# Will this change to a Trainium2 kernel pass its check?

The kernel runs 3 model parts in a row (pythia410, gru, glmedge) on the 8 cores of one Trainium2 chip. It is written with Tile and Bass and kept as a source tree under src/, which a build step joins into one file. The check builds it, runs it in the instruction-level simulator with the race detector on, and compares the outputs with a reference. The source before the change passes.

## The change

~~~diff
--- a/src/pythia410/attend.py
+++ b/src/pythia410/attend.py
@@ -13,30 +13,28 @@
             pairs.append((bank, pe.mark(pe.eng.matmul(bank.f32(n), m.qk[rows, h, ts], m.qk[rows, 2 + h, c * 512:c * 512 + n], start=True, stop=True))))
         for h, (bank, a) in enumerate(pairs):
             s, out = bank.f32(n), m.mx[:, j, h, c:c + 1]
-            dve.wait(a, m.nm_free[j], k.rest, before[h])
+            dve.wait(a, m.nm_free[j], m.nm_clear, k.rest, before[h])
             if c == 0 and not last:
                 b = dve.mark(dve.eng.tensor_reduce(out, s, axis=AX.X, op=ALU.max, negate=True))
             else:
                 first = m.mx[:, j, h, c - 1:c] if c else -FAR
                 mask = k.wide[:, 512 - n:512] if last else k.wide[:, 0:1].to_broadcast([P, n])
-                b = dve.mark(dve.eng.tensor_tensor_reduce(s, s, mask, -1.0, first, op0=ALU.add, op1=ALU.min, accum_out=m.nm[:, j, h:h + 1] if last else out))
+                b = dve.mark(dve.eng.tensor_tensor_reduce(s, s, mask, -1.0, first, op0=ALU.add, op1=ALU.min, accum_out=m.nm[:, j, 64 * (1 - h):64 * (1 - h) + 1] if last else out))
             bank.free = (b,)
             before[h] = m.nm_in[t] = b
         yield 0.03 + n * 0.0005
 def shift(L, m, k, ring, t):
     pe, dve, j, ts = L.pe, L.dve, t % 2, slice(t * P, (t + 1) * P)
     bank = ring.take(pe)
-    pe.wait(m.nm_in[t])
-    rows = [slice(64, 65), slice(0, 1)]
-    for h in range(2):
-        ins = turn(pe, bank.bf16(BF16, P)[rows[h], :], m.nm[:, j, h:h + 1], k.ident)
-    m.nm_free[j] = a = pe.mark(ins)
+    pe.wait(m.nm_in[t], m.nm_clear)
+    out = bank.bf16(BF16, P)[0:65, :]
+    m.nm_free[j] = a = pe.mark(turn(pe, out, m.nm[:, j, :], k.ident))
     dve.wait(a)
     for h in range(2):
-        ins = dve.eng.tensor_copy(m.qk[rows[h], h, ts], bank.bf16(BF16, P)[rows[h], :])
+        ins = dve.eng.tensor_copy(m.qk[0:1, 1, ts] if h else m.qk[64:65, 0, ts], out[0:1, :] if h else out[64:65, :])
     m.nm_in[t] = dve.mark(ins)
     bank.free = (m.nm_in[t],)
-    yield 0.14
+    yield 0.07
 def weights(L, m, k, ring, t):
     pe, act, ts = L.pe, L.act, slice(t * P, (t + 1) * P)
     for h in range(2):
@@ -45,7 +43,7 @@
             jn = min(4, t + 1 - j0)
             bank = ring.take(pe)
             s = bank.f32(jn, P)
-            pe.wait(m.nm_in[t], m.pick_in, k.rest)
+            pe.wait(m.nm_in[t], m.zeros_in, k.rest)
             for j in range(j0, j0 + jn):
                 ins = pe.eng.matmul(s[:, j - j0, :], m.qk[:, 2 + h, j * P:(j + 1) * P], m.qk[:, h, ts], start=True, stop=(j != t))
                 if j == t:
--- a/src/pythia410/loads.py
+++ b/src/pythia410/loads.py
@@ -1,7 +1,7 @@
 from src.common.names import P, bass
 from src.pythia410.config import CH
 def vectors(m, stream, i, part):
-    cols = ((("g_a", 0, 8), ("b_a", 8, 8)), (("g_m", 16, 8), ("b_m", 24, 8), ("b_up", 32, 4), ("b_o", 36, 1), ("b_down", 37, 1)))[part]
+    cols = ((("g_a", 0, 8), ("b_a", 8, 8)), (("g_m", 16, 8), ("b_m", 24, 8), ("b_up", 32, 4)), (("b_o", 36, 1), ("b_down", 37, 1)))[part]
     m.vec_in[part] = [stream.load(m.vecb[:, at:at + n], i[name].rearrange("(p k) -> p k", p=P)) for name, at, n in cols]
 def biases(m, stream, i):
     m.brow_in = [stream.load(m.brow[:, a, :], i[k].rearrange("(o p) -> o p", o=1)) for a, k in enumerate(("b_q", "b_k", "b_v"))]
--- a/src/pythia410/plan.py
+++ b/src/pythia410/plan.py
@@ -8,10 +8,10 @@
             ("vecb", (P, 38), BF16), ("vec", (P, 38), F32), ("cs", (P, 2, 8, NT), BF16), ("st", (P, 3, 2, 6), F32), ("mv", (P, 3, 2), F32), ("rs", (P, 3), F32),
             ("fr", (P, 2, 4, 16), F32), ("m4", (P, 2, 4, 4, 8), F32), ("qb", (P, 2, 4, 64), BF16),
             ("wdn", (P, 4, D), BF16), ("wo", (P, D), BF16), ("qk", (P, 4, T), BF16), ("va", (P, NT, 2, 65), BF16),
-            ("mx", (P, 2, 2, 4), F32), ("idle", (P, 1), F32), ("nm", (P, 2, 2), BF16), ("xs", (P, CHUNKS - 1, KT, 32), BF16, (0, 4)), ("pT", (P, 4, NT, P), BF16, (1, 5)), ("rc", (P, 2, 2), F32),
+            ("mx", (P, 2, 2, 4), F32), ("idle", (P, 1), F32), ("nm", (P, 2, 65), BF16), ("xs", (P, CHUNKS - 1, KT, 32), BF16, (0, 4)), ("pT", (P, 4, NT, P), BF16, (1, 5)), ("rc", (P, 2, 2), F32),
             ("mix", (P, 2, 2, 64), BF16), ("mixT", (P, 2, CH), BF16), ("hid", (P, 2, 4, CH), BF16),
             ("part", (P, CORES, CH), BF16, (1, 5)), ("recv", (P, CORES, CH), BF16),
-            ("xc", (P, NT, P), BF16), ("y0T", (P, CH), BF16), ("odd", (P, 4, P), BF16), ("rowsT", (P, 2, P), BF16),
+            ("xc", (P, NT, P), BF16), ("sum", (P, 4, P), F32), ("y0T", (P, CH), BF16), ("odd", (P, 4, P), BF16), ("rowsT", (P, 2, P), BF16),
             ("xg", (P, CORES, 512), BF16)]
 def place(arena, at):
     f, mid = arena.table("p", front(), at, (0, 4))
@@ -23,6 +23,6 @@
     m.xh_in, m.xh_done, m.x_in, m.xs_in, m.land_in, m.xT_in, m.xT_done, m.vec_in = {}, {}, {}, {}, {}, {0: [None] * 2}, {}, {}
     m.qb_free, m.qk_in, m.v_in, m.nm_in, m.nm_free, m.pT_in, m.pT_free = [None] * 2, {}, {}, {}, [None] * 2, {}, [None] * 4
     m.mix_free, m.mixT_in, m.mixT_free, m.hid_in, m.hid_free = [None] * 2, {}, [None] * 2, {}, [None] * 2
-    m.part_in, m.part_sent, m.mix_in, m.recv_in, m.y_read, m.rows_sent, m.xg_in = {}, [None] * 2, {}, {}, None, (), {}
+    m.part_in, m.part_sent, m.mix_in, m.recv_in, m.y_read, m.rows_sent, m.xg_in, m.sum_free = {}, [None] * 2, {}, {}, None, (), {}, None
     return m, mid, end
 
--- a/src/pythia410/prepare.py
+++ b/src/pythia410/prepare.py
@@ -3,20 +3,18 @@
 from src.common.pe import chain, turn
 from src.pythia410.config import KT, NT, T
 def zeros(L, m, k):
-    act = L.act
-    act.wait(k.rest)
+    pool = L.pool
     for i in range(4):
-        rows = slice(0, 64) if i % 2 else slice(64, P)
-        ins = act.eng.copy(m.qk[rows, i, :], k.wide[rows, 0:1].to_broadcast([64, T]))
-    m.zeros_in = act.mark(ins)
+        ins = pool.eng.memset(m.qk[0:64, i, :] if i % 2 else m.qk[64:P, i, :], 0.0)
+    pool.wait(pool.mark(ins))
+    for h in range(2):
+        ins = pool.eng.memset(m.qk[0:1, 3, :] if h else m.qk[64:65, 2, :], 1.0)
+    m.zeros_in = m.pick_in = pool.mark(ins)
 def constants(L, m, k):
+    m.nm_clear = L.pool.mark(L.pool.eng.memset(m.nm[:], 0.0))
     m.ones_in = L.pool.mark(L.pool.eng.memset(m.va[:, :, :, 64:65], 1.0))
-    L.act.wait(k.ready, m.zeros_in)
+    L.act.wait(k.ready)
     k.wide_in = L.act.mark(L.act.eng.copy(k.ident32[:], k.ident[:]))
-    for h in range(2):
-        row = slice(0, 1) if h else slice(64, 65)
-        ins = L.act.eng.copy(m.qk[row, 2 + h, :], k.ones[row, 0:1].to_broadcast([1, T]))
-    m.pick_in = L.act.mark(ins)
 def angles(L, m, k, ring):
     pe, dve = L.pe, L.dve
     bank = ring.take(pe)
@@ -45,7 +43,7 @@
 def up(L, m, ring):
     pe, dve = L.pe, L.dve
     dve.wait(*m.vec_in[1])
-    ready = dve.mark(dve.eng.tensor_copy(m.vec[:, 16:38], m.vecb[:, 16:38]))
+    ready = dve.mark(dve.eng.tensor_copy(m.vec[:, 16:36], m.vecb[:, 16:36]))
     bank = ring.take(pe)
     pe.wait(*m.vec_in[1], *m.wup_in)
     out = bank.f32(4)
@@ -54,7 +52,8 @@
     a = pe.mark(ins)
     dve.wait(a, ready)
     b = dve.mark(dve.eng.tensor_tensor(m.bup[:], out, m.vec[:, 32:36], op=ALU.add))
-    dve.eng.tensor_tensor(m.bout[:], m.vec[:, 36:37], m.vec[:, 37:38], op=ALU.add)
     bank.free = (b,)
     m.wup_ready = fold(L, [m.wup[:, j, :] for j in range(KT)], m.vec[:, 16:16 + KT], a, ready, act=2)
+    dve.wait(*m.vec_in[2])
+    dve.mark(dve.eng.tensor_tensor(m.bout[:], m.vecb[:, 36:37], m.vecb[:, 37:38], op=ALU.add))
 
--- a/src/pythia410/qkv.py
+++ b/src/pythia410/qkv.py
@@ -26,8 +26,8 @@
         for i in range(2):
             ins = turn(pe, tq[:, i, :], m.qb[:, j, 2 * i:2 * i + 2, :].rearrange("p h e -> p (h e)"), k.ident)
         m.qb_free[j] = b = pe.mark(ins)
-        act.wait(b, m.zeros_in)
-        dve.wait(b, m.zeros_in)
+        act.wait(b)
+        dve.wait(b)
         m.qk_in[t] = (act.mark(act.eng.copy(m.qk[0:64, 0:4:2, ts], tq[0:64])), dve.mark(dve.eng.tensor_copy(m.qk[64:P, 1:4:2, ts], tq[64:P])))
         bank.free = m.qk_in[t]
         yield 0.13
--- a/src/pythia410/total.py
+++ b/src/pythia410/total.py
@@ -1,25 +1,27 @@
-from src.common.names import ACT, ALU, BF16, CORES, P
-from src.common.pe import chain, turn
+from src.common.names import ALU, BF16, P
+from src.common.pe import turn
 def total(L, m, k, ring, X, Q, c, y0d):
-    pe, act, dve = L.pe, L.act, L.dve
+    pe, act, dve, pool = L.pe, L.act, L.dve, L.pool
     for j in range(2):
         t, ts = 2 * c + j, slice(j * P, (j + 1) * P)
         bank = ring.take(pe)
         s = bank.f32(P)
         pe.wait(m.xc_in)
-        pe.eng.matmul(s, m.xc[:, t, :], k.ident[:], start=True, stop=False)
-        pe.wait(m.recv_in[c][j])
-        a = pe.mark(chain(pe, s, [(k.ident[:], m.recv[:, i, ts]) for i in range(CORES)], first=False))
+        a = pe.mark(pe.eng.matmul(s, m.xc[:, t, :], k.ident[:], start=True, stop=True))
+        pool.wait(m.recv_in[c][j], m.sum_free)
+        b = pool.mark(pool.eng.tensor_tensor(m.sum[:], m.recv[:, 0:4, ts], m.recv[:, 4:8, ts], op=ALU.add))
+        for n in (2, 1):
+            pool.wait(b)
+            b = pool.mark(pool.eng.tensor_tensor(m.sum[:, 0:n], m.sum[:, 0:n], m.sum[:, n:2 * n], op=ALU.add))
+        dve.wait(a, b)
+        add = lambda out, cut: dve.mark(dve.eng.scalar_tensor_tensor(out, m.sum[:, 0, cut], m.bout[:], s[:, cut], op0=ALU.add, op1=ALU.add))
         if c < 4:
-            odd = slice(j * P // 2, (j + 1) * P // 2)
-            dve.wait(a)
-            o = dve.mark(dve.eng.tensor_scalar(m.odd[:, c, odd], s[:, 1:P:2], m.bout[:], None, op0=ALU.add))
-            m.xg_in[t], _ = X.odd.gather(m.xg[:, :, t * P // 2:(t + 1) * P // 2], m.odd[:, c, odd], "R p t -> S p R t", o)
-            act.wait(o)
-        act.wait(a, m.y_read)
-        y = act.mark(act.eng.activation(m.y0T[:, ts], s, ACT.Identity, bias=m.bout[:]))
+            o = add(m.odd[:, c, j * P // 2:(j + 1) * P // 2], slice(1, P, 2))
+            m.xg_in[t], _ = X.odd.gather(m.xg[:, :, t * P // 2:(t + 1) * P // 2], m.odd[:, c, j * P // 2:(j + 1) * P // 2], "R p t -> S p R t", o)
+        dve.wait(m.y_read)
+        y = m.sum_free = add(m.y0T[:, ts], slice(0, P))
         bank.free = (y,)
-        yield 0.6
+        yield 0.1
     bank = ring.take(pe)
     pe.wait(y)
     out = bank.bf16(BF16, 2, P)
--- a/src/schedule.py
+++ b/src/schedule.py
@@ -26,15 +26,15 @@
 def begin(w):
     L, S, Q, k, p, ring = w.L, w.S, w.Q, w.k, w.p, w.ring
     loads.own_tokens(p, S, w.pi, w.pid)
+    loads.vectors(p, S, w.pi, 1)
     loads.up_weights(p, S, w.pi)
-    loads.vectors(p, S, w.pi, 1)
+    loads.vectors(p, S, w.pi, 2)
     table(L, p, k)
     p.warmed = warm(L, ring, 3, p.xin[:, 1, 0:128], p.xin[:, 1, 0:512], *p.x_in[1])
     norm(L, p, k, 0)
     prepare.angles(L, p, k, ring)
     consts.rest(L, k)
     first(L, p, k, ring, 0)
-    prepare.zeros(L, p, k)
 def prepares(w):
     L, k, p, ring = w.L, w.k, w.p, w.ring
     prepare.qkv(L, p, k, ring)
@@ -42,6 +42,8 @@
     prepare.constants(L, p, k)
     yield 0.0
     prepare.up(L, p, ring)
+    yield 0.0
+    prepare.zeros(L, p, k)
     yield 0.0
 def others(w):
     L, k, v, g, e = w.L, w.k, w.v, w.g, w.e
@@ -142,7 +144,7 @@
     e_loads.out_weights(e, S, w.ei, p.xT_done[4])
     yield 0.0
 ORDER = (
-    ("L NPNPN FF N TP FF VV UU BB UU A O L BBBB T X",
+    ("L NPNPN FF N TPP FF VV UU BB UU A O L BBBB T X",
      "FF O BBBB UU B FF UU A XL BBBBBBBBBT",
      "VV O F BB F C BBBB UU FF BBBB C B UU A C LL BBBB G B GG BBBB",
      "X VVVV F B C B F M GGG C BBBBBBBB FF 0 T UU BBBB CO L B G BVB GG BVB 0 BVBBVBB",
@@ -151,7 +153,7 @@
      "G GG E 2 U C FF KK LL V C 1 U V 1 U V E U A B C 2 V G GG",
      "BBB EEE 2 BBB 1 V 2 KK LL 2 V EEEE G B GG 3 BBBBBB E KK L BB E BB 2 B E BB E 4 3 BB E E 3 BB 3 E 3 BB E E B 4 4 C 4 4"),
     ("CC EEE 3",),
-    ("W 4",),
+    ("4",),
 )
 def parts(w):
     chains = dict(P=prepares(w), N=norms(w.L, w.p, w.k, w.ring), F=fronts(w), V=maxima(w), U=ups(w), X=spreads(w), B=backs(w), C=close(w), T=late_sends(w), O=others(w), G=gru_steps(w), W=fillers(w), A=tables(w),
~~~

## Review

Nothing has been printed yet beyond the change itself. Which files does src/ contain, so that the semaphores and the schedule order can be opened?

~~~text
$ wc -l src/*
    1 src/NAME
  206 src/build.py
   23 src/common/arena.py
   38 src/common/banks.py
   19 src/common/consts.py
   25 src/common/exchange.py
   13 src/common/fold.py
   30 src/common/lanes.py
    9 src/common/names.py
   23 src/common/norms.py
    7 src/common/pe.py
   29 src/common/point.py
   30 src/common/sections.py
   20 src/common/stream.py
   26 src/common/vectors.py
    4 src/common/weave.py
   73 src/glmedge/attend.py
    7 src/glmedge/config.py
   20 src/glmedge/loads.py
   28 src/glmedge/output.py
   24 src/glmedge/plan.py
   38 src/glmedge/prepare.py
   50 src/glmedge/project.py
    8 src/gru/config.py
   15 src/gru/loads.py
   82 src/gru/mlp.py
   17 src/gru/plan.py
   33 src/gru/prepare.py
   37 src/gru/steps.py
   87 src/main.py
   88 src/pythia410/attend.py
   12 src/pythia410/config.py
   25 src/pythia410/down.py
   57 src/pythia410/ln.py
   23 src/pythia410/loads.py
   27 src/pythia410/plan.py
   59 src/pythia410/prepare.py
   33 src/pythia410/qkv.py
   12 src/pythia410/rope.py
   34 src/pythia410/total.py
   16 src/pythia410/up.py
  164 src/schedule.py
 1572 total
~~~

The last result listed the files, among them src/schedule.py with 164 lines and the pythia410 folder. In what order does src/schedule.py start the loads, zeros, constants and up parts?

~~~text
$ cat -n src/schedule.py | sed -n '1,80p'
1	from src.common import consts
2	from src.common.weave import play
3	from src.glmedge import attend as e_attend
4	from src.glmedge import loads as e_loads
5	from src.glmedge import prepare as e_prepare
6	from src.glmedge import project as e_project
7	from src.glmedge.output import output
8	from src.gru import loads as g_loads
9	from src.gru import mlp as g_mlp
10	from src.gru import prepare as g_prepare
11	from src.gru import steps
12	from src.gru.config import GROUPS
13	from src.pythia410 import attend, loads, prepare
14	from src.pythia410.down import down
15	from src.pythia410.ln import first, norm, norms, send, spread, warm
16	from src.pythia410.qkv import qkv
17	from src.pythia410.total import total
18	from src.pythia410.up import table, up
19	def first_loads(w):
20	    p, S, Q = w.p, w.S, w.Q
21	    loads.angles(p, S, w.pi)
22	    loads.vectors(p, S, w.pi, 0)
23	    loads.biases(p, S, w.pi)
24	    loads.first_tokens(p, Q, w.pi)
25	    loads.qkv_weights(p, Q, w.pi)
26	def begin(w):
27	    L, S, Q, k, p, ring = w.L, w.S, w.Q, w.k, w.p, w.ring
28	    loads.own_tokens(p, S, w.pi, w.pid)
29	    loads.up_weights(p, S, w.pi)
30	    loads.vectors(p, S, w.pi, 1)
31	    table(L, p, k)
32	    p.warmed = warm(L, ring, 3, p.xin[:, 1, 0:128], p.xin[:, 1, 0:512], *p.x_in[1])
33	    norm(L, p, k, 0)
34	    prepare.angles(L, p, k, ring)
35	    consts.rest(L, k)
36	    first(L, p, k, ring, 0)
37	    prepare.zeros(L, p, k)
38	def prepares(w):
39	    L, k, p, ring = w.L, w.k, w.p, w.ring
40	    prepare.qkv(L, p, k, ring)
41	    yield 0.0
42	    prepare.constants(L, p, k)
43	    yield 0.0
44	    prepare.up(L, p, ring)
45	    yield 0.0
46	def others(w):
47	    L, k, v, g, e = w.L, w.k, w.v, w.g, w.e
48	    g_loads.vectors(v, w.S, w.gi, w.pid)
49	    e_loads.vectors(v, w.S, w.ei)
50	    yield 0.0
51	    e_prepare.tables(L, e)
52	    e_loads.angles(e, w.S, w.ei)
53	    yield 0.0
54	    v.turn(L, w.ring.take(L.pe), k.ident, k.ready)
55	    yield from g_prepare.state(L, g, v, k, w.ring)
56	    yield from e_prepare.rotation(L, e, k)
57	def fronts(w):
58	    for c in range(5):
59	        yield from qkv(w.L, w.p, w.k, w.ring, c)
60	def maxima(w):
61	    for t in range(10):
62	        yield from attend.peaks(w.L, w.p, w.k, w.ring, t)
63	def spreads(w):
64	    for c in range(1, 5):
65	        yield from spread(w.L, w.p, c)
66	def ups(w):
67	    for c in range(5):
68	        yield from up(w.L, w.p, w.k, w.ring, c)
69	def tables(w):
70	    while True:
71	        table(w.L, w.p, w.k)
72	        yield 0.0
73	def fillers(w):
74	    while True:
75	        warm(w.L, w.ring, 2, w.k.ident[:], w.k.wide[:], w.k.rest)
76	        yield 0.5
77	def backs(w):
78	    L, p, k, ring = w.L, w.p, w.k, w.ring
79	    for c in range(5):
80	        front = [(f, t) for f in (attend.shift, attend.weights) for t in (2 * c, 2 * c + 1)]
~~~

Of the second half of src/schedule.py only the parts in the diff are printed yet. How do the lines from 81 on order the parts, and what is the chain W, whose letter the change takes out of ORDER?

~~~text
$ cat -n src/schedule.py | sed -n '81,160p'
81	        for f, t in sorted(front, key=lambda x: x[1]) if c == 4 else front:
82	            yield from f(L, p, k, ring, t)
83	        for t in (2 * c, 2 * c + 1):
84	            yield from attend.mix(L, p, k, ring, t)
85	        yield from attend.turn_mix(L, p, k, ring, c)
86	        yield from down(L, p, ring, w.X, c)
87	def late_sends(w):
88	    for c in range(1, 5):
89	        send(w.p, w.X, c, w.p.land_in.get(c - 1), *(w.p.recv_in[0] if c == 4 else ()))
90	        yield 0.0
91	def close(w):
92	    for c in range(5):
93	        yield from total(w.L, w.p, w.k, w.ring, w.X, w.Q, c, w.y0d)
94	def gru_steps(w):
95	    for s in range(8):
96	        yield from steps.drive(w.L, w.g, w.p.xg, w.p.xg_in, s)
97	        yield from steps.step(w.L, w.g, w.v, w.X, s)
98	def gru_rows(w, n):
99	    L, g, k, ring = w.L, w.g, w.k, w.ring
100	    yield from g_mlp.project(L, g, w.v, ring, w.X, w.p.odd, n)
101	    yield from g_mlp.center(L, g, k, ring, n)
102	    yield from g_mlp.widen(L, g, k, ring, w.X, n)
103	    yield from g_mlp.narrow(L, g, k, ring, w.X, w.Q, w.y1d[n], n)
104	    if n == 0:
105	        yield from g_mlp.first(L, g, k, ring, w.X, w.e.yg[:])
106	def glm_keys(w):
107	    for q in range(6):
108	        yield from e_prepare.keys(w.L, w.e, w.k, w.ring, q)
109	def glm(w):
110	    L, e, k, ring = w.L, w.e, w.k, w.ring
111	    yield from e_project.rms(L, e, w.v, k, ring, w.pid, w.g.yg_in)
112	    yield from e_project.project(L, e, ring)
113	    yield from e_project.rotate(L, e, k, ring)
114	    yield from e_attend.scores(L, e, k, ring)
115	    yield from e_attend.soft(L, e, k, ring)
116	    yield from e_attend.mix(L, e, ring, w.X)
117	    yield from output(L, e, k, ring, w.X, w.Q, w.pid, w.y2d)
118	def later_loads(w):
119	    S, p, g, e = w.S, w.p, w.g, w.e
120	    S.longest = 512
121	    loads.down_weights(p, S, w.pi)
122	    yield 0.0
123	    S.ahead = 8
124	    S.lane.wait(p.land_in[1])
125	    loads.columns(p, S, w.pi, w.pid)
126	    g_loads.recurrent(g, S, w.gi, w.pid)
127	    yield 0.0
128	    S.ahead = 4
129	    g_loads.mlp(g, S, w.gi)
130	    yield 0.0
131	    for q in range(6):
132	        e_loads.keys(e, S, w.ei, q)
133	        yield 0.0
134	        if q == 1:
135	            e_loads.kv_weights(e, S, w.ei)
136	            e_loads.values(e, S, w.ei)
137	            yield 0.0
138	            e_loads.q_weights(e, S, w.ei, 0, *p.xT_in[4], p.xT_done[3])
139	            yield 0.0
140	            e_loads.q_weights(e, S, w.ei, 1)
141	            yield 0.0
142	    e_loads.out_weights(e, S, w.ei, p.xT_done[4])
143	    yield 0.0
144	ORDER = (
145	    ("L NPNPN FF N TP FF VV UU BB UU A O L BBBB T X",
146	     "FF O BBBB UU B FF UU A XL BBBBBBBBBT",
147	     "VV O F BB F C BBBB UU FF BBBB C B UU A C LL BBBB G B GG BBBB",
148	     "X VVVV F B C B F M GGG C BBBBBBBB FF 0 T UU BBBB CO L B G BVB GG BVB 0 BVBBVBB",
149	     "00 BB U 0 G U C GG A X LL BBBB 1 C BBBB 0 0 BBBB C"),
150	    ("B GGG 1 BBBB 1 BBBBB FF",
151	     "G GG E 2 U C FF KK LL V C 1 U V 1 U V E U A B C 2 V G GG",
152	     "BBB EEE 2 BBB 1 V 2 KK LL 2 V EEEE G B GG 3 BBBBBB E KK L BB E BB 2 B E BB E 4 3 BB E E 3 BB 3 E 3 BB E E B 4 4 C 4 4"),
153	    ("CC EEE 3",),
154	    ("W 4",),
155	)
156	def parts(w):
157	    chains = dict(P=prepares(w), N=norms(w.L, w.p, w.k, w.ring), F=fronts(w), V=maxima(w), U=ups(w), X=spreads(w), B=backs(w), C=close(w), T=late_sends(w), O=others(w), G=gru_steps(w), W=fillers(w), A=tables(w),
158	                  M=g_prepare.mlp(w.L, w.g, w.v, w.ring), K=glm_keys(w), E=glm(w), L=later_loads(w))
159	    rows = ([*w.y0d[0:3], w.y1d[0]], 512), ([w.y0d[3], *w.y1d[1:3]], 4096), ([w.y0d[4], w.y1d[3], w.y2d], 4096), ([w.y1d[4]], 4096)
160	    chains |= {str(n): gru_rows(w, n) for n in range(len(GROUPS))}
~~~

Lines 144 to 158 give the order before the change: TP, which the diff makes TPP, comes before FF VV UU BB, and W is the chain of warm fillers. One hazard: shift on dve writes rows 64 and 0 of m.qk and lost the wait on zeros_in made in qkv. What do the remaining lines of attend.py wait for?

~~~text
$ cat -n src/pythia410/attend.py | sed -n '1,80p'
1	from src.common.names import ACT, ALU, AX, BF16, FAR, P
2	from src.common.pe import turn
3	from src.pythia410.config import SCALE
4	def peaks(L, m, k, ring, t):
5	    pe, dve, j, ts = L.pe, L.dve, t % 2, slice(t * P, (t + 1) * P)
6	    nk = (t + 1) * P
7	    n_c, before = -(-nk // 512), [None] * 2
8	    for c in range(n_c):
9	        n, last, pairs = min(512, nk - c * 512), c == n_c - 1, []
10	        for h in range(2):
11	            bank, rows = ring.take(pe), slice(64 * h, 64 * h + 64)
12	            pe.wait(*m.qk_in[t])
13	            pairs.append((bank, pe.mark(pe.eng.matmul(bank.f32(n), m.qk[rows, h, ts], m.qk[rows, 2 + h, c * 512:c * 512 + n], start=True, stop=True))))
14	        for h, (bank, a) in enumerate(pairs):
15	            s, out = bank.f32(n), m.mx[:, j, h, c:c + 1]
16	            dve.wait(a, m.nm_free[j], k.rest, before[h])
17	            if c == 0 and not last:
18	                b = dve.mark(dve.eng.tensor_reduce(out, s, axis=AX.X, op=ALU.max, negate=True))
19	            else:
20	                first = m.mx[:, j, h, c - 1:c] if c else -FAR
21	                mask = k.wide[:, 512 - n:512] if last else k.wide[:, 0:1].to_broadcast([P, n])
22	                b = dve.mark(dve.eng.tensor_tensor_reduce(s, s, mask, -1.0, first, op0=ALU.add, op1=ALU.min, accum_out=m.nm[:, j, h:h + 1] if last else out))
23	            bank.free = (b,)
24	            before[h] = m.nm_in[t] = b
25	        yield 0.03 + n * 0.0005
26	def shift(L, m, k, ring, t):
27	    pe, dve, j, ts = L.pe, L.dve, t % 2, slice(t * P, (t + 1) * P)
28	    bank = ring.take(pe)
29	    pe.wait(m.nm_in[t])
30	    rows = [slice(64, 65), slice(0, 1)]
31	    for h in range(2):
32	        ins = turn(pe, bank.bf16(BF16, P)[rows[h], :], m.nm[:, j, h:h + 1], k.ident)
33	    m.nm_free[j] = a = pe.mark(ins)
34	    dve.wait(a)
35	    for h in range(2):
36	        ins = dve.eng.tensor_copy(m.qk[rows[h], h, ts], bank.bf16(BF16, P)[rows[h], :])
37	    m.nm_in[t] = dve.mark(ins)
38	    bank.free = (m.nm_in[t],)
39	    yield 0.14
40	def weights(L, m, k, ring, t):
41	    pe, act, ts = L.pe, L.act, slice(t * P, (t + 1) * P)
42	    for h in range(2):
43	        slot = 2 * (t % 2) + h
44	        for j0 in range(0, t + 1, 4):
45	            jn = min(4, t + 1 - j0)
46	            bank = ring.take(pe)
47	            s = bank.f32(jn, P)
48	            pe.wait(m.nm_in[t], m.pick_in, k.rest)
49	            for j in range(j0, j0 + jn):
50	                ins = pe.eng.matmul(s[:, j - j0, :], m.qk[:, 2 + h, j * P:(j + 1) * P], m.qk[:, h, ts], start=True, stop=(j != t))
51	                if j == t:
52	                    ins = pe.eng.matmul(s[:, j - j0, :], k.ident[:], k.mask[:], start=False, stop=True)
53	            a = pe.mark(ins)
54	            act.wait(a, m.pT_free[slot], *m.xh_done.values())
55	            m.pT_in[slot] = act.mark(act.eng.activation(m.pT[:, slot, j0:j0 + jn, :], s, ACT.Exp, scale=SCALE))
56	            bank.free = (m.pT_in[slot],)
57	            yield 0.06 * jn
58	def mix(L, m, k, ring, t):
59	    pe, dve, r = L.pe, L.dve, t % 2
60	    bank = ring.take(pe)
61	    o = bank.f32(2, 65)
62	    for h in range(2):
63	        slot = 2 * r + h
64	        pe.wait(m.pT_in[slot], m.v_in[t], m.ones_in)
65	        for j in range(t + 1):
66	            ins = pe.eng.matmul(o[:, h, :], m.pT[:, slot, j, :], m.va[:, j, h, :], start=(j == 0), stop=(j == t))
67	        m.pT_free[slot] = a = pe.mark(ins)
68	        if h == 0:
69	            yield 0.055 * (t + 1)
70	    dve.wait(a)
71	    b = dve.mark(dve.eng.reciprocal(m.rc[:, r, :], o[:, :, 64]))
72	    dve.wait(b, m.mix_free[r])
73	    b = dve.mark(dve.eng.tensor_tensor(m.mix[:, r], o[:, :, 0:64], m.rc[:, r, :].unsqueeze(2).to_broadcast([P, 2, 64]), op=ALU.mult))
74	    bank.free = (b,)
75	    m.mix_in[t] = b
76	    yield 0.055 * (t + 1)
77	def turn_mix(L, m, k, ring, c):
78	    pe, dve = L.pe, L.dve
79	    bank = ring.take(pe)
80	    out = bank.bf16(BF16, 2, P)
~~~

The schedule lines showed that qkv is the chain F. Which engines does qkv use and does dve wait for pool work that follows the zeros?

~~~text
$ cat -n src/pythia410/qkv.py | sed -n '1,33p'
1	from src.common.names import ALU, BF16, P
2	from src.common.pe import chain, turn
3	from src.pythia410.config import KT
4	from src.pythia410.rope import rope
5	def qkv(L, m, k, ring, c):
6	    pe, act, dve = L.pe, L.act, L.dve
7	    add, ready = dve.eng.tensor_tensor, []
8	    for j in range(2):
9	        t = 2 * c + j
10	        bank = ring.take(pe)
11	        pe.wait(m.xT_in[c][j], *m.wqkv_ready)
12	        a = pe.mark(chain(pe, bank.f32(3, P), [(m.xT[c % 2][:, i, j * P:(j + 1) * P], m.wqkv[:, :, i, :]) for i in range(KT)]))
13	        s = bank.f32(6, 64)
14	        dve.wait(a, m.qb_free[j], m.bqkv_in)
15	        r = dve.mark(add(m.fr[:, j], s[:, 0:4, 0:16], m.bqkv[:, 0:4, 0:16], op=ALU.add))
16	        q = dve.mark(add(m.qb[:, j, :, 16:64], s[:, 0:4, 16:64], m.bqkv[:, 0:4, 16:64], op=ALU.add))
17	        m.v_in[t] = dve.mark(add(m.va[:, t, :, 0:64], s[:, 4:6, :], m.bqkv[:, 4:6, :], op=ALU.add))
18	        bank.free = (m.v_in[t],)
19	        ready.append((q, rope(L.pool, m, t, j, r)))
20	        yield 1.5
21	    for j in range(2):
22	        t = 2 * c + j
23	        bank = ring.take(pe)
24	        pe.wait(*ready[j])
25	        tq, ts = bank.bf16(BF16, 2, P), slice(t * P, (t + 1) * P)
26	        for i in range(2):
27	            ins = turn(pe, tq[:, i, :], m.qb[:, j, 2 * i:2 * i + 2, :].rearrange("p h e -> p (h e)"), k.ident)
28	        m.qb_free[j] = b = pe.mark(ins)
29	        act.wait(b, m.zeros_in)
30	        dve.wait(b, m.zeros_in)
31	        m.qk_in[t] = (act.mark(act.eng.copy(m.qk[0:64, 0:4:2, ts], tq[0:64])), dve.mark(dve.eng.tensor_copy(m.qk[64:P, 1:4:2, ts], tq[64:P])))
32	        bank.free = m.qk_in[t]
33	        yield 0.13
~~~

The diff only shows a part of prepare.py. Which waits and engines surround zeros, constants, angles and up there?

~~~text
$ cat -n src/pythia410/prepare.py | sed -n '1,59p'
1	from src.common.fold import fold
2	from src.common.names import ALU, BF16, P
3	from src.common.pe import chain, turn
4	from src.pythia410.config import KT, NT, T
5	def zeros(L, m, k):
6	    act = L.act
7	    act.wait(k.rest)
8	    for i in range(4):
9	        rows = slice(0, 64) if i % 2 else slice(64, P)
10	        ins = act.eng.copy(m.qk[rows, i, :], k.wide[rows, 0:1].to_broadcast([64, T]))
11	    m.zeros_in = act.mark(ins)
12	def constants(L, m, k):
13	    m.ones_in = L.pool.mark(L.pool.eng.memset(m.va[:, :, :, 64:65], 1.0))
14	    L.act.wait(k.ready, m.zeros_in)
15	    k.wide_in = L.act.mark(L.act.eng.copy(k.ident32[:], k.ident[:]))
16	    for h in range(2):
17	        row = slice(0, 1) if h else slice(64, 65)
18	        ins = L.act.eng.copy(m.qk[row, 2 + h, :], k.ones[row, 0:1].to_broadcast([1, T]))
19	    m.pick_in = L.act.mark(ins)
20	def angles(L, m, k, ring):
21	    pe, dve = L.pe, L.dve
22	    bank = ring.take(pe)
23	    pe.wait(k.ready, *m.csr_in)
24	    out = bank.bf16(BF16, 16, NT)
25	    for a in range(2):
26	        for n in range(8):
27	            ins = turn(pe, out[:, 8 * a + n, :], m.csr[:, a, n:1024:8], k.ident)
28	    a = pe.mark(ins)
29	    dve.wait(a)
30	    m.cs_in = dve.mark(dve.eng.tensor_copy(m.cs[:].rearrange("p a n t -> p (a n) t"), out))
31	    bank.free = (m.cs_in,)
32	def qkv(L, m, k, ring):
33	    pe, dve = L.pe, L.dve
34	    dve.wait(*m.vec_in[0])
35	    ready = dve.mark(dve.eng.tensor_copy(m.vec[:, 0:16], m.vecb[:, 0:16]))
36	    bank = ring.take(pe)
37	    pe.wait(k.ready, *m.vec_in[0], *m.wqkv_in, *m.brow_in)
38	    out = bank.f32(3, P)
39	    used = [pe.mark(chain(pe, out, [(m.vecb[:, 8 + j:9 + j].to_broadcast([P, P]), m.wqkv[:, :, j, :])], first=(j == 0), last=False)) for j in range(KT)]
40	    a = pe.mark(chain(pe, out, [(k.ones[0:1, :], m.brow[:])], first=False))
41	    m.wqkv_ready = fold(L, [m.wqkv[:, :, j, :] for j in range(KT)], m.vec[:, 0:KT], ready, used=used)
42	    dve.wait(a)
43	    m.bqkv_in = dve.mark(dve.eng.tensor_copy(m.bqkv[:].rearrange("p a e -> p (a e)"), bank.f32(384)))
44	    bank.free = (m.bqkv_in,)
45	def up(L, m, ring):
46	    pe, dve = L.pe, L.dve
47	    dve.wait(*m.vec_in[1])
48	    ready = dve.mark(dve.eng.tensor_copy(m.vec[:, 16:38], m.vecb[:, 16:38]))
49	    bank = ring.take(pe)
50	    pe.wait(*m.vec_in[1], *m.wup_in)
51	    out = bank.f32(4)
52	    for h in range(4):
53	        ins = chain(pe, out[:, h:h + 1], [(m.wup[:, j, h:512:4], m.vecb[:, 24 + j:25 + j]) for j in range(KT)])
54	    a = pe.mark(ins)
55	    dve.wait(a, ready)
56	    b = dve.mark(dve.eng.tensor_tensor(m.bup[:], out, m.vec[:, 32:36], op=ALU.add))
57	    dve.eng.tensor_tensor(m.bout[:], m.vec[:, 36:37], m.vec[:, 37:38], op=ALU.add)
58	    bank.free = (b,)
59	    m.wup_ready = fold(L, [m.wup[:, j, :] for j in range(KT)], m.vec[:, 16:16 + KT], a, ready, act=2)
~~~

The schedule does not show how engines and marks work. How do wait and mark in lanes.py order instructions within one engine and across engines?

~~~text
$ cat -n src/common/lanes.py | sed -n '1,30p'
1	class Lane:
2	    def __init__(self, tc, eng, name, lanes):
3	        self.eng, self.sem, self.n, self.base, self.seen, self.last = eng, tc.alloc_semaphore(f"lane_{name}"), 0, 0, {}, -1
4	        self.marks, self.lanes, self.name = [], lanes, name
5	        lanes[self.sem.num] = self
6	    def mark(self, ins):
7	        at = int(ins.ins.name.split("-")[1])
8	        if at <= self.last:
9	            raise ValueError(f"{ins.ins.name} is marked behind I-{self.last}")
10	        self.last = at
11	        ins.then_inc(self.sem, 1)
12	        self.n += 1
13	        self.marks.append(at)
14	        return self.sem, self.n
15	    def flag(self):
16	        if self.n > self.base:
17	            self.wait((self.sem, self.n))
18	        return self.mark(self.eng.nop())
19	    def wait(self, *marks):
20	        for sem, n in filter(None, marks):
21	            if self.seen.get(sem.num, 0) < n:
22	                base = self.lanes[sem.num].base if sem.num in self.lanes else 0
23	                if n > base:
24	                    self.eng.wait_ge(sem, n - base)
25	                self.seen[sem.num] = n
26	class Lanes:
27	    def __init__(self, tc):
28	        nc, lanes = tc.nc, {}
29	        for k, eng in (("pe", nc.tensor), ("act", nc.scalar), ("dve", nc.vector), ("pool", nc.gpsimd), ("sp", nc.sync)):
30	            setattr(self, k, Lane(tc, eng, k, lanes))
~~~

In attend.py shift now waits on nm_in, nm_clear and its PE mark, and m.zeros_in is waited for by weights on pe; rope in qkv runs on pool before the zeros for chunk 0. Where in src/ are pool instructions, pool waits and pool marks, so that any ordering of dve behind the zeros can be found?

~~~text
$ grep -rnE 'pool|zeros_in|pick_in|nm_clear' src
src/main.py:69:                    getattr(w.X, n).settle(w.L.pool)
src/main.py:70:                w.L.pool.wait(*w.hello)
src/common/sections.py:16:    work = [lanes.pe, lanes.act, lanes.dve, lanes.pool]
src/common/sections.py:27:            done.setdefault((lanes.pool.sem, 1), []).append(ap)
src/common/names.py:8:ENGINES = {mybir.EngineType.PE: "pe", mybir.EngineType.Activation: "act", mybir.EngineType.DVE: "dve", mybir.EngineType.Pool: "pool", mybir.EngineType.SP: "sp"}
src/common/lanes.py:29:        for k, eng in (("pe", nc.tensor), ("act", nc.scalar), ("dve", nc.vector), ("pool", nc.gpsimd), ("sp", nc.sync)):
src/common/consts.py:5:    pool = L.pool
src/common/consts.py:6:    g = pool.eng
src/common/consts.py:7:    pool.wait(pool.mark(g.memset(k.ident[:], 0.0)))
src/common/consts.py:10:    k.ready = pool.mark(g.memset(k.ones[:], 1.0))
src/common/consts.py:12:    pool = L.pool
src/common/consts.py:13:    g = pool.eng
src/common/consts.py:14:    a = pool.mark(g.memset(k.mask[:], 0.0)), pool.mark(g.memset(k.wide[:], 0.0))
src/common/consts.py:16:    pool.wait(*a)
src/common/consts.py:19:    k.rest = pool.mark(ins)
src/common/exchange.py:3:        self.pool, self.depth, self.k = lanes.pool, depth, 0
src/common/exchange.py:11:        g, (turn, i) = self.pool.eng, divmod(self.k, self.depth)
src/common/exchange.py:13:        self.pool.wait(*after)
src/common/exchange.py:15:        self.pool.flag()
src/common/exchange.py:18:        inc = self.pool.eng.remote_dma_broadcast_local_sem_inc
src/common/exchange.py:24:    ins = lanes.pool.eng.remote_sem_update_broadcast(heard, told)
src/common/norms.py:4:    pool, n, lane = L.pool, v.shape[0], lane or L.dve
src/common/norms.py:9:    pool.wait(k.ready, lane.mark(ins))
src/common/norms.py:10:    return pool.mark(pool.eng.tensor_tensor(col, col, k.power[0:n, :], op=ALU.pow))
src/common/point.py:7:        self.pool, self.sp, self.section, self.open = lanes.pool, lanes.sp, 0, 0
src/common/point.py:11:        g, sent = self.pool.eng, self.sent[source]
src/common/point.py:14:        self.pool.wait(*after)
src/pythia410/rope.py:2:def rope(pool, m, t, j, ready):
src/pythia410/rope.py:3:    g = pool.eng
src/pythia410/rope.py:6:    pool.wait(ready, m.cs_in)
src/pythia410/rope.py:9:    x = pool.mark(ins)
src/pythia410/rope.py:10:    pool.wait(x)
src/pythia410/rope.py:12:    return pool.mark(g.tensor_tensor(m.qb[:, j, :, 8:16], m.m4[:, j, 2], m.m4[:, j, 3], op=ALU.add))
src/pythia410/prepare.py:11:    m.zeros_in = act.mark(ins)
src/pythia410/prepare.py:13:    m.ones_in = L.pool.mark(L.pool.eng.memset(m.va[:, :, :, 64:65], 1.0))
src/pythia410/prepare.py:14:    L.act.wait(k.ready, m.zeros_in)
src/pythia410/prepare.py:19:    m.pick_in = L.act.mark(ins)
src/pythia410/attend.py:48:            pe.wait(m.nm_in[t], m.pick_in, k.rest)
src/pythia410/qkv.py:19:        ready.append((q, rope(L.pool, m, t, j, r)))
src/pythia410/qkv.py:29:        act.wait(b, m.zeros_in)
(51 lines in all)
~~~

Line 2 of schedule.py imports play. How does weave.py turn the letters into steps?

~~~text
$ cat -n src/common/weave.py | sed -n '1,4p'
1	def play(chains, *lines):
2	    for letter in "".join(lines).replace(" ", ""):
3	        if next(chains[letter], None) is None:
4	            raise ValueError(f"no piece of {letter} is left")
~~~

weave.py plays one generator step per letter, so after the zeros come two turns of qkv, two peaks, two ups and shift 0 and 1, with rope earlier. UU stands between VV and BB in the first section. Which engines do up and table use, and what does dve wait for there?

~~~text
$ cat -n src/pythia410/up.py | sed -n '1,16p'
1	from src.common.names import ACT
2	from src.common.pe import chain
3	from src.pythia410.config import CH, KT
4	def table(L, m, k):
5	    L.act.wait(k.ready)
6	    L.act.eng.activation(m.idle[:], k.ones[:, 0:1], ACT.Exp)
7	def up(L, m, k, ring, c):
8	    pe, act = L.pe, L.act
9	    for h in range(4):
10	        bank = ring.take(pe)
11	        pe.wait(*m.xT_in[c], *m.wup_ready)
12	        m.xT_done[c] = pe.mark(chain(pe, bank.f32(CH), [(m.wup[:, i, h:512:4], m.xT[c % 2][:, i, :]) for i in range(KT)]))
13	        act.wait(m.xT_done[c], m.hid_free[c % 2])
14	        m.hid_in[c] = act.mark(act.eng.activation(m.hid[:, c % 2, h, :], bank.f32(CH), ACT.Gelu_apprx_tanh, bias=m.bup[:, h:h + 1]))
15	        bank.free = (m.hid_in[c],)
16	        yield 1.0
~~~

With the change, no dve wait read so far between the zeros and shift 0 and 1 is for a pool mark at or behind the zeros. A second hazard is that the pool reads m.recv in total, where the pe did so before. What does down.py wait for before m.recv is overwritten?

~~~text
$ cat -n src/pythia410/down.py | sed -n '1,25p'
1	from src.common.names import P
2	from src.common.pe import chain
3	def down(L, m, ring, X, c):
4	    pe, act, r = L.pe, L.act, c % 2
5	    m.recv_in[c] = [None] * 2
6	    for j in range(2):
7	        ts = slice(j * P, (j + 1) * P)
8	        for g in range(2):
9	            bank = ring.take(pe)
10	            s = bank.f32(4, P)
11	            pe.wait(m.mixT_in[c], m.hid_in[c], *m.wdn_in)
12	            for a in range(4):
13	                cols = slice((4 * g + a) * P, (4 * g + a + 1) * P)
14	                ins = chain(pe, s[:, a, :], [(m.wo[:, cols], m.mixT[:, r, ts])] + [(m.wdn[:, i, cols], m.hid[:, r, i, ts]) for i in range(4)])
15	                if a == 1:
16	                    yield 0.65
17	            b = pe.mark(ins)
18	            act.wait(b, m.part_sent[j], m.cs_in)
19	            m.part_in[c] = act.mark(act.eng.copy(m.part[:, 4 * g:4 * g + 4, ts], s))
20	            bank.free = (m.part_in[c],)
21	            if g == 1:
22	                m.recv_in[c][j], m.part_sent[j] = X.part.swap(m.recv[:, :, ts], m.part[:, :, ts], "R p S t -> S p R t", m.part_in[c], m.xg_in.get(2 * c - 2 + j))
23	            yield 0.65
24	    m.mixT_free[r] = m.hid_free[r] = b
25	    yield 0.0
~~~

The diff does not show the end of total.py. What do the lines after the loop wait for on y0T and what sets y_read?

~~~text
$ cat -n src/pythia410/total.py | sed -n '1,34p'
1	from src.common.names import ACT, ALU, BF16, CORES, P
2	from src.common.pe import chain, turn
3	def total(L, m, k, ring, X, Q, c, y0d):
4	    pe, act, dve = L.pe, L.act, L.dve
5	    for j in range(2):
6	        t, ts = 2 * c + j, slice(j * P, (j + 1) * P)
7	        bank = ring.take(pe)
8	        s = bank.f32(P)
9	        pe.wait(m.xc_in)
10	        pe.eng.matmul(s, m.xc[:, t, :], k.ident[:], start=True, stop=False)
11	        pe.wait(m.recv_in[c][j])
12	        a = pe.mark(chain(pe, s, [(k.ident[:], m.recv[:, i, ts]) for i in range(CORES)], first=False))
13	        if c < 4:
14	            odd = slice(j * P // 2, (j + 1) * P // 2)
15	            dve.wait(a)
16	            o = dve.mark(dve.eng.tensor_scalar(m.odd[:, c, odd], s[:, 1:P:2], m.bout[:], None, op0=ALU.add))
17	            m.xg_in[t], _ = X.odd.gather(m.xg[:, :, t * P // 2:(t + 1) * P // 2], m.odd[:, c, odd], "R p t -> S p R t", o)
18	            act.wait(o)
19	        act.wait(a, m.y_read)
20	        y = act.mark(act.eng.activation(m.y0T[:, ts], s, ACT.Identity, bias=m.bout[:]))
21	        bank.free = (y,)
22	        yield 0.6
23	    bank = ring.take(pe)
24	    pe.wait(y)
25	    out = bank.bf16(BF16, 2, P)
26	    for j in range(2):
27	        ins = turn(pe, out[:, j, :], m.y0T[:, j * P:(j + 1) * P], k.ident)
28	    m.y_read = b = pe.mark(ins)
29	    act.wait(b, *m.rows_sent)
30	    r = act.mark(act.eng.copy(m.rowsT[:], out))
31	    bank.free = (r,)
32	    dst = y0d[c].rearrange("(j p) (r c) -> p j r c", p=P, c=P)
33	    m.rows_sent = Q.store(dst[:, :, 0, :], m.rowsT[:], r), X.first.send("y0", lambda rank: dst[:, :, rank, :], m.rowsT[:], r)
34	    yield 0.13
~~~

The lost order of the zeros before shift stays open on the read lines. Does the check report a data race on m.qk?

## Verdict

1. The zeros of m.qk move from act in begin to pool as the fourth P step; both waits on zeros_in leave qkv. The turns write other rows (0:64 of tiles 0 and 2, 64:P of 1 and 3), so they need none.
2. shift copies on dve into rows 64 of tile 0 and 0 of tile 1, which zeros also clears. Before, dve.wait(b, m.zeros_in) at qkv.py 30 stood ahead on dve.
3. Now shift waits for nm_in, nm_clear and its pe mark. nm_clear comes from constants, one P step before up and two before zeros. After zeros the order is FF (turns of chunk 0, whose rope marks are older), VV, UU (pe and act), BB = shift 0 and 1. None of those read lines waits for a pool mark behind zeros; zeros_in is first waited for by pe in weights, after both shifts. Memset and copy are unordered: this weighs most and should fire.
4. recv: swap waits xg_in of 2c-2+j; that gather waits o, and o waits pool's sum mark b. sum is guarded by sum_free. Closed.
5. nm: peaks and shift wait for nm_clear; columns 64 and 0 turn into rows 64 and 0. Closed.

Forecast: data race.

## The check

~~~text
tile_stack_pythia410_gru_glmedge.py: 40 modules, 1408 lines
E   concourse.bass_interp.WorkerRaceCondition: Worker process crashed during simulation: 1 (exit code 1), 2 (exit code 1), 3 (exit code 1), 4 (exit code 1), 5 (exit code 1), 6 (exit code 1), 7 (exit code 1), 8 (exit code 1)
E   Worker 1 raised bass_rust.RaceCondition: Single-core race (core 0)
E   WRITE(timed_kernel/p_qk_124) without proper synchronization with prior op WRITE(timed_kernel/p_qk_124) which is Pool instruction #32, but this WRITE is only synchronized with Pool instructions through #31.
E   Prior Instruction I-520 :  PL Memset out=[dt.bfloat16@timed_kernel/p_qk_124_set+327680:[[5120, 64], [1, 1280]]] mode=Const constant=0  layer=timed_kernel
E   Current Instruction I-582 : DVE TensorCopy wait:S[lane_pe]>=26 out=[dt.bfloat16@timed_kernel/p_qk_124_set+327680:[[5120, 1], [1, 128]]] in=[dt.bfloat16@bank3_set+65536:[[1024, 1], [1, 128]]]  layer=timed_kernel
E   Prior WRITE AP: PhysicalAccessPattern(ap=[[5120, 64], [1, 1280]], offset=327680, dtype=dt.bfloat16, dynamic_ap_info=None, memref='timed_kernel/p_qk_124', memsetref='timed_kernel/p_qk_124_set', shape_register=None, bass_ap=None)
E   Current WRITE AP: PhysicalAccessPattern(ap=[[5120, 1], [1, 128]], offset=327680, dtype=dt.bfloat16, dynamic_ap_info=None, memref='timed_kernel/p_qk_124', memsetref='timed_kernel/p_qk_124_set', shape_register=None, bass_ap=None)
E   Shadow view of prior WRITE:316
E   Shadow view of current WRITE:382
E   Prior Instruction Traceback:
E     File "test_sim_stack_pythia410_gru_glmedge.py", line 1161, in test_tile_stack_pythia410_gru_glmedge
E       _rtest()
E     File "test_sim_stack_pythia410_gru_glmedge.py", line 867, in test_tile_stack_pythia410_gru_glmedge
E       _ret = tile_stack_pythia410_gru_glmedge_kernel(tc, ins, outs)
E     File "src/main.py:44, in tile_stack_pythia410_gru_glmedge_kernel
E       store(tc, w, schedule__parts(w), tensors)
E     File "src/main.py:65, in store
E       rows, longest = next(parts)
E     File "src/schedule.py:165, in schedule__parts
E       common_weave__play(chains, *lines)
E     File "src/common/weave.py:3, in common_weave__play
E       if next(chains[letter], None) is None:
E     File "src/schedule.py:46, in schedule__prepares
E       pythia410_prepare__zeros(L, p, k)
E     File "src/pythia410/prepare.py:8, in pythia410_prepare__zeros
E       ins = pool.eng.memset(m.qk[0:64, i, :] if i % 2 else m.qk[64:common_names__P, i, :], 0.0)
E   Current Instruction Traceback:
E     File "test_sim_stack_pythia410_gru_glmedge.py", line 1161, in test_tile_stack_pythia410_gru_glmedge
E       _rtest()
E     File "test_sim_stack_pythia410_gru_glmedge.py", line 867, in test_tile_stack_pythia410_gru_glmedge
E       _ret = tile_stack_pythia410_gru_glmedge_kernel(tc, ins, outs)
E     File "src/main.py:44, in tile_stack_pythia410_gru_glmedge_kernel
E       store(tc, w, schedule__parts(w), tensors)
E     File "src/main.py:65, in store
E       rows, longest = next(parts)
E     File "src/schedule.py:165, in schedule__parts
E       common_weave__play(chains, *lines)
E     File "src/common/weave.py:3, in common_weave__play
E       if next(chains[letter], None) is None:
E     File "src/schedule.py:84, in schedule__backs
...
E     File "src/pythia410/attend.py:34, in pythia410_attend__shift
E       ins = dve.eng.tensor_copy(m.qk[0:1, 1, ts] if h else m.qk[64:65, 0, ts], out[0:1, :] if h else out[64:65, :])
E   caused by RuntimeError: in instruction I-582: OpDebugInfo(OpDebugInfoData { op_name: None, tensorizer_id: None, filename: Some("tile_stack_pythia410_gru_glmedge.py"), lineno: Some(972), bass_funcname: Some("pythia410_attend__shift"), kernel_name: Some("test_tile_stack_pythia410_gru_glmedge:timed_kernel"), 
E   (The other workers' errors are in this exception's `raised`, and on stderr.)
1 failed
~~~

## Finding the cause

The check answered the question with a single-core race on p_qk between Pool memset I-520 and DVE copy I-582. Does the check pass once shift waits for zeros_in on dve?

The message names two writes of p_qk: Pool Memset I-520 from prepare.zeros (64 partitions, 1280 columns) and DVE TensorCopy I-582 from attend.shift (one partition, 128 columns) at the same offset 327680. The copy is ordered only through Pool instruction 31, while the memset is number 32. The change moved the zeros from act to pool, behind up in the fourth P step, and took m.zeros_in out of dve.wait(b, m.zeros_in) in qkv.py. That wait had stood ahead of shift on dve and so had covered its copies. On dve, shift now waits only for its pe mark, and the pool marks behind that one, such as nm_clear and the rope marks of chunk 0, are older than the zeros. weights waits for zeros_in on pe, but comes after shift 0 and 1. With the zeros on pool, nothing took the place of the removed wait in qkv.py ahead of these copies.

~~~diff
--- a/src/pythia410/attend.py
+++ b/src/pythia410/attend.py
@@ -29,7 +29,7 @@
     pe.wait(m.nm_in[t], m.nm_clear)
     out = bank.bf16(BF16, P)[0:65, :]
     m.nm_free[j] = a = pe.mark(turn(pe, out, m.nm[:, j, :], k.ident))
-    dve.wait(a)
+    dve.wait(a, m.zeros_in)
     for h in range(2):
         ins = dve.eng.tensor_copy(m.qk[0:1, 1, ts] if h else m.qk[64:65, 0, ts], out[0:1, :] if h else out[64:65, :])
     m.nm_in[t] = dve.mark(ins)
~~~

The race on p_qk should go away, because the dve copies of shift now wait for the last pool memset, whose mark follows all zeros. The zeros stay on pool and qkv stays free of the wait. The check likely passes; the order of the m.bout read in total is the likeliest remainder, as it was not fully traced.

~~~text
tile_stack_pythia410_gru_glmedge.py: 40 modules, 1408 lines
Relative error of output 0 in the simulator: 3.566e-03
Relative error of output 1 in the simulator: 4.822e-03
Relative error of output 2 in the simulator: 5.893e-03
1 passed
~~~

## Why

In src/pythia410/prepare.py the change moves the zeros of m.qk from act to pool, and in src/schedule.py it puts them behind prepare.up. It also takes m.zeros_in out of the dve.wait in src/pythia410/qkv.py that stood ahead of shift's dve copies in src/pythia410/attend.py. The check raised RaceCondition on p_qk: DVE TensorCopy I-582 was synchronized with Pool instructions only through #31, while Memset I-520 was #32. With m.zeros_in added to shift's dve.wait, and nothing else altered, the check passed. No run isolates the move of the zeros from the dropped wait.

In the source before the change and in the version that passed, dve waited for zeros_in before shift's copies into m.qk, in qkv or in shift itself; in the version that failed, neither place held that wait.

Read before the verdict: src/schedule.py:1-80, src/schedule.py:81-160, src/pythia410/attend.py:1-80, src/pythia410/qkv.py:1-33, src/pythia410/prepare.py:1-59, src/common/lanes.py:1-30, src/common/weave.py:1-4, src/pythia410/up.py:1-16, src/pythia410/down.py:1-25, src/pythia410/total.py:1-34.
